# Will this change to a Trainium2 kernel pass its check?

The kernel runs 3 model parts in a row (bertl, olmo1, exaone) on the 8 cores of one Trainium2 chip. It is written with Tile and Bass and kept as a source tree under src/, which a build step joins into one file. The check builds it, runs it in the instruction-level simulator with the race detector on, and compares the outputs with a reference. The source before the change passes.

## The change

~~~diff
--- a/src/common/arena.py
+++ b/src/common/arena.py
@@ -5,7 +5,7 @@
 END = WORK + 78592
 SIZE = {BF: 2, F32: 4}
 CONSTANTS = {
-    "tab": (0, [128, 612], BF),
+    "tab": (0, [128, 560], BF),
     "ones_f": (1248, [128, 128], F32),
     "ones_h": (1760, [128, 2, 128], BF),
     "eps": (2272, [128, 2], F32),
@@ -13,6 +13,7 @@
     "b_raw": (2656, [70, 128], BF),
     "scaled_bq": (2912, [128, 2], F32),
     "y0": (3072, [128, 8, 96], BF),
+    "prod": (3072, [64, 4, 8, 4], F32),
     "y0_rows": (4608, [96, 1024], BF),
     "trig": (6656, [128, 2, 512], BF),
     "o_vec": (8704, [128, 32], F32),
@@ -24,7 +25,7 @@
     "one_col": (11168, [128, 1], F32),
 }
 BERTL = {
-    "tab_f": (53248, [128, 612], F32),
+    "tab_f": (53248, [128, 560], F32),
     "xb": (0, [128, 3, 1024], BF),
     "xo": (8704, [96, 1024], BF),
     "xt": (10752, [128, 8, 384], BF),
@@ -105,16 +106,15 @@
     "qf_sq": (48320, [128, 48], F32),
     "root3": (48512, [128, 2, 48], F32),
     "qr": (48896, [128, 5, 16], BF),
-    "qp": (49056, [128, 8, 4, 16], BF),
-    "stat3": (50688, [64, 8], F32),
-    "prod": (50816, [64, 4, 16], F32),
+    "qp": (49056, [128, 4, 2, 8, 4], BF),
+    "stat3": (50688, [128, 8], F32),
     "vn": (51072, [16, 64], BF),
     "d3e": (61440, [128, 8, 256], BF),
-    "p3": (65536, [64, 1024], BF),
-    "pt3": (67584, [128, 8, 64], BF),
-    "diag": (68608, [64, 16, 64], F32),
-    "mix3": (72704, [64, 64], F32),
-    "mix3e": (72960, [64, 4, 64], BF),
+    "p3": (65536, [128, 1024], BF),
+    "pt3": (67584, [128, 8, 128], BF),
+    "diag": (69632, [128, 4, 64], F32),
+    "mix3": (72704, [128, 64], F32),
+    "mix3e": (72960, [128, 4, 64], BF),
     "mt3": (73472, [128, 2, 16], BF),
     "sq3": (73536, [128, 16, 16], F32),
     "part3": (74560, [128, 16], F32),
@@ -128,8 +128,13 @@
     "gate3": (78336, [128, 4, 16], F32),
     "one_row": (67712, [1, 128], F32),
 }
-def share(k, a, b):
-    return k.span[a][0] < k.span[b][1] and k.span[b][0] < k.span[a][1]
+def kin(k, name):
+    found, todo = {name}, [name]
+    while todo:
+        lo, hi = k.span[todo.pop()]
+        todo += (new := {n for n, (a, b) in k.span.items() if a < hi and lo < b} - found)
+        found |= new
+    return found
 def place(k):
     nc = k.nc
     base = (nc.sbuf_base + 31) // 32 * 32
--- a/src/common/tables.py
+++ b/src/common/tables.py
@@ -1,12 +1,9 @@
 import numpy as np
 I = np.arange(128)
-HB = np.arange(64)
-def pair_columns():
-    a = np.zeros((128, 8, 16))
-    for j in range(8):
-        a[:64, j, 2 * j] = 1.0
-        a[64:, j, 2 * j + 1] = 1.0
-    return a.reshape(128, 128)
+D64 = np.arange(64)
+USED, SEQ, HEAD = I % 32 < 16, I // 32 * 4 + I % 32 // 4, I % 4
+def rows(table):
+    return table * USED[:, None]
 def rotation(width):
     a, half = np.zeros((128, 128)), width // 2
     for base in range(0, 128, width):
@@ -19,7 +16,7 @@
     d = np.arange(32)
     for which, lo in enumerate((0, 64, 0)):
         for base in (0, 64):
-            plain[lo + HB, which, base + HB] = 1.0
+            plain[lo + D64, which, base + D64] = 1.0
             rot[lo + d + 32, which, base + d] = -1.0
             rot[lo + d, which, base + d + 32] = 1.0
     return plain.reshape(128, 384), rot.reshape(128, 384)
@@ -28,10 +25,11 @@
     "causal": np.where(I[None, :] > I[:, None], -1e30, 0.0),
     "rot128": rotation(128),
     "sum16": I[:, None] % 16 == np.arange(16)[None, :],
-    "pair": pair_columns(),
-    "same_b": HB[:, None] % 16 == np.arange(16)[None, :],
-    "same_h": HB[:, None] // 16 == np.arange(4)[None, :],
-    "spread_b": np.arange(16)[:, None] == HB[None, :] % 16,
+    "pair": (2 * (np.arange(8) // 4)[None, :] + (I // 64)[:, None] == np.arange(8)[None, :] % 4),
+    "same_b": rows(SEQ[:, None] == np.arange(16)[None, :]),
+    "same_h": rows(HEAD[:, None] == np.arange(4)[None, :]),
+    "own": rows(SEQ[:, None] % 4 == np.arange(4)[None, :]),
+    "spread_b": rows(SEQ[:, None] == np.arange(16)[None, :]).T,
 }
 EXACT = {
     "mean64": (I[:, None] // 64 == I[None, :] // 64) / 64.0,
--- a/src/exaone/query.py
+++ b/src/exaone/query.py
@@ -1,7 +1,7 @@
 from src.common.banks import emptied, filled, work
 from src.common.exchange import ARRIVED, gather
 from src.common.norms import rsqrt
-from src.common.kit import ACT, ALU, EXP_LN, over_tiles
+from src.common.kit import ACT, ALU, EXP_LN
 from src.common.stream import fetched, rows_view, slot
 from src.exaone import plan
 from src.exaone.config import EPS
@@ -31,6 +31,8 @@
         mm = k.pe.matmul(k.bank[b][:16, :64], x[:, m, :], wkv[:, 1, m, :], start=m == 0, stop=m == 15)
     mm.then_inc(k.ready[b])
     b, r = work(u)
+    k.dve.memset(k.t["qp"][:, :, :, 4:, :], 0.0)
+    k.dve.memset(k.t["prod"][:, :, 4:, :], 0.0)
     k.dve.memset(k.t["qf"][:, 2], 0.0).then_inc(k.sem("e_qf"))
     k.dve.wait_ge(k.sem("e_qf"), 1)
     k.dve.wait_ge(*filled(k, work, u))
@@ -65,8 +67,10 @@
     k.dve.tensor_copy(qr[:, :4].rearrange("p (t h) b -> p h t b", h=2), ps[:, :4].rearrange("p (h t) b -> p h t b", h=2))
     k.dve.tensor_copy(qr[:, 4], ps[:, 4]).then_inc(k.free[b])
     k.dve.wait_ge(*emptied(k, work, base("rotate")))
-    pair = k.tab["pair"].rearrange("p (j b) -> p j b", j=8)
-    blocks = [128, 8, 4, 16]
-    k.dve.tensor_tensor(k.t["qp"][:], qr[:, :4].unsqueeze(1).to_broadcast(blocks), pair.unsqueeze(2).to_broadcast(blocks), ALU.mult).then_inc(k.sem("e_qp"))
-    k.dve.tensor_tensor(k.t["prod"][:], qr[:64, :4], over_tiles(qr[:64, 4], 4), ALU.mult).then_inc(k.sem("e_qp"))
+    grouped = qr[:, :4].rearrange("p h (g b) -> p g b h", g=4)
+    for jj in range(2):
+        mask = k.tab["pair"][:, jj * 4 : jj * 4 + 4].unsqueeze(1).unsqueeze(3).to_broadcast([128, 4, 4, 4])
+        k.dve.tensor_tensor(k.t["qp"][:, :, jj, :4, :], grouped, mask, ALU.mult).then_inc(k.sem("e_qp"))
+    key = qr[:64, 4].rearrange("p (g b) -> p g b", g=4).unsqueeze(3).to_broadcast([64, 4, 4, 4])
+    k.dve.tensor_tensor(k.t["prod"][:, :, :4, :], grouped[:64], key, ALU.mult).then_inc(k.sem("e_qp"))
 
--- a/src/exaone/softmax.py
+++ b/src/exaone/softmax.py
@@ -7,30 +7,32 @@
     return k.t["stat3"][:, c : c + 1]
 def score(k):
     u = base("score", ring=2)
-    k.pe.wait_ge(k.sem("e_qp"), 2)
+    k.pe.wait_ge(k.sem("e_qp"), 3)
     b, r = work(base("score"))
     k.pe.wait_ge(k.free[b], r)
-    k.pe.matmul(k.bank[b][:64, :1], k.t["prod"][:].rearrange("p h b -> p (h b)"), k.t["one_col"][:64, :], start=True, stop=True).then_inc(k.ready[b])
+    k.pe.matmul(k.bank[b][:, :1], k.t["prod"][:].rearrange("p g b h -> p (g b h)"), k.t["one_col"][:64, :], start=True, stop=True).then_inc(k.ready[b])
     for z in range(2):
         b, r = hold(u + z)
         k.pe.wait_ge(k.free[b], r)
-        for j in range(8):
-            mm = k.pe.matmul(k.bank[b][:64, :], k.t["qp"][:, j].rearrange("p h b -> p (h b)"), k.t["kt"][:, j, z * 512 : z * 512 + 512], start=j == 0, stop=j == 7)
+        for jj in range(2):
+            for g in range(4):
+                q = k.t["qp"][:, g, jj].rearrange("p b h -> p (b h)")
+                mm = k.pe.matmul(k.bank[b][32 * g : 32 * g + 32, :], q, k.t["kt"][:, 2 * g + jj, z * 512 : z * 512 + 512], start=jj == 0, stop=jj == 1)
         mm.then_inc(k.ready[b])
     new, rn = work(base("score"))
-    both = k.psum[:64, hold(u)[0] * 512 : hold(u)[0] * 512 + 1024]
+    both = k.psum[:, hold(u)[0] * 512 : hold(u)[0] * 512 + 1024]
     for z in range(2):
         k.dve.wait_ge(*filled(k, hold, u + z))
     k.dve.tensor_reduce(col(k, MAX), both, X, ALU.max).then_inc(k.sem("e_soft"))
     k.dve.wait_ge(k.sem("e_soft"), 1)
     k.dve.wait_ge(k.ready[new], rn + 1)
-    k.dve.tensor_scalar(col(k, BIAS), col(k, MAX), k.bank[new][:64, :1], -SCALE, ALU.max, ALU.mult).then_inc(k.sem("e_soft"))
+    k.dve.tensor_scalar(col(k, BIAS), col(k, MAX), k.bank[new][:, :1], -SCALE, ALU.max, ALU.mult).then_inc(k.sem("e_soft"))
     k.act.preload_act_table_set(EXP_LN)
     k.act.wait_ge(k.sem("e_soft"), 2)
     for z in range(2):
         b, r = hold(u + z)
-        k.act.activation(k.t["p3"][:, z * 512 : z * 512 + 512], k.bank[b][:64, :], ACT.Exp, bias=col(k, BIAS), scale=SCALE, accum_out=col(k, SUM0 + z)).then_inc(k.free[b])
-    k.act.activation(col(k, NEW), k.bank[new][:64, :1], ACT.Exp, bias=col(k, BIAS), scale=SCALE).then_inc(k.free[new])
+        k.act.activation(k.t["p3"][:, z * 512 : z * 512 + 512], k.bank[b], ACT.Exp, bias=col(k, BIAS), scale=SCALE, accum_out=col(k, SUM0 + z)).then_inc(k.free[b])
+    k.act.activation(col(k, NEW), k.bank[new][:, :1], ACT.Exp, bias=col(k, BIAS), scale=SCALE).then_inc(k.free[new])
     k.dve.wait_ge(*emptied(k, work, base("score")))
     k.dve.tensor_scalar(col(k, TOTAL), col(k, SUM0), col(k, SUM1), col(k, NEW), ALU.add, ALU.add).then_inc(k.sem("e_soft"))
     k.dve.wait_ge(k.sem("e_soft"), 3)
@@ -42,8 +44,8 @@
         k.pe.wait_ge(*emptied(k, hold, u + z))
     k.pe.wait_ge(k.free[b], r)
     for a in range(8):
-        last = k.pe.transpose(half_words(k, b)[:, a * 64 : a * 64 + 64], k.t["p3"][:, a * 128 : a * 128 + 128], k.tab["ident"][:64, :64])
+        last = k.pe.transpose(half_words(k, b)[:, a * 128 : a * 128 + 128], k.t["p3"][:, a * 128 : a * 128 + 128], k.tab["ident"])
     last.then_inc(k.ready[b])
     k.dve.wait_ge(k.ready[b], r + 1)
-    k.dve.tensor_copy(k.t["pt3"][:], half_words(k, b)[:, :512].rearrange("p (a c) -> p a c", a=8)).then_inc(k.free[b])
+    k.dve.tensor_copy(k.t["pt3"][:], half_words(k, b).rearrange("p (a c) -> p a c", a=8)).then_inc(k.free[b])
 
--- a/src/exaone/values.py
+++ b/src/exaone/values.py
@@ -1,45 +1,42 @@
-from src.common.banks import emptied, filled, hold, turn, work
+from src.common.banks import emptied, turn, work
 from src.common.kit import ALU, X, over_tiles, over_tokens
 from src.common.stream import fetched, slot
 from src.exaone import plan
 from src.exaone.softmax import INV, NEW, col
 from src.order import base
 def mix(k):
-    u = base("mix3", ring=2)
+    u = base("mix3")
     k.pe.wait_ge(*emptied(k, turn, base("weights", ring=1)))
     k.pe.wait_ge(*emptied(k, work, base("project") + 1))
-    b, r = work(base("mix3"))
+    b, r = work(u)
     k.pe.wait_ge(k.free[b], r)
-    k.pe.matmul(k.bank[b][:64, :64], k.tab["spread_b"][:16, :], k.t["vn"][:], start=True, stop=True).then_inc(k.ready[b])
+    k.pe.matmul(k.bank[b][:, :64], k.tab["spread_b"][:16, :], k.t["vn"][:], start=True, stop=True).then_inc(k.ready[b])
     for z in range(2):
         fetched(k, k.pe, plan.N_V + z)
-        v = slot(k, plan.N_V + z).rearrange("p (b a d) -> p b a d", b=8, a=8)
-        b, r = hold(u + z)
-        k.pe.wait_ge(k.free[b], r)
-        for a in range(8):
-            mm = k.pe.matmul(k.bank[b][:64, :], k.t["pt3"][:, a, :], v[:, :, a, :], start=a == 0, stop=a == 7)
-        mm.then_inc(k.ready[b])
-    diag, own = k.t["diag"], k.tab["same_b"][:64, :]
-    for z in range(2):
-        b, r = hold(u + z)
-        k.dve.wait_ge(*filled(k, hold, u + z))
-        k.dve.tensor_tensor(diag[:, 8 * z : 8 * z + 8], k.bank[b][:64, :].rearrange("p (b d) -> p b d", b=8), over_tokens(own[:, 8 * z : 8 * z + 8], 64), ALU.mult).then_inc(k.free[b])
-    for z in range(2):
-        k.dve.wait_ge(*emptied(k, hold, u + z))
-    k.dve.tensor_reduce(k.t["mix3"][:], diag[:].rearrange("p b d -> p d b"), X, ALU.add).then_inc(k.sem("e_mix"))
-    b, r = work(base("mix3"))
+    b, r = work(u + 1)
+    k.pe.wait_ge(k.free[b], r)
+    for a in range(8):
+        for g in range(4):
+            v = slot(k, plan.N_V + g // 2).rearrange("p (b a d) -> p b a d", b=8, a=8)[:, g % 2 * 4 : g % 2 * 4 + 4, a, :]
+            mm = k.pe.matmul(k.bank[b][32 * g : 32 * g + 32, :256], k.t["pt3"][:, a, 32 * g : 32 * g + 32], v, start=a == 0, stop=a == 7)
+    mm.then_inc(k.ready[b])
+    k.dve.wait_ge(k.ready[b], r + 1)
+    k.dve.tensor_tensor(k.t["diag"][:], k.bank[b][:, :256].rearrange("p (b d) -> p b d", b=4), over_tokens(k.tab["own"], 64), ALU.mult).then_inc(k.free[b])
+    k.dve.wait_ge(k.free[b], r + 1)
+    k.dve.tensor_reduce(k.t["mix3"][:], k.t["diag"][:].rearrange("p b d -> p d b"), X, ALU.add).then_inc(k.sem("e_mix"))
+    b, r = work(u)
     k.dve.wait_ge(k.sem("e_mix"), 1)
     k.dve.wait_ge(k.ready[b], r + 1)
-    k.dve.scalar_tensor_tensor(k.t["mix3"][:], k.bank[b][:64, :64], col(k, NEW), k.t["mix3"][:], ALU.mult, ALU.add).then_inc(k.free[b])
-    k.dve.wait_ge(*emptied(k, work, base("mix3")))
+    k.dve.scalar_tensor_tensor(k.t["mix3"][:], k.bank[b][:, :64], col(k, NEW), k.t["mix3"][:], ALU.mult, ALU.add).then_inc(k.free[b])
+    k.dve.wait_ge(k.free[b], r + 1)
     k.dve.wait_ge(k.sem("e_soft"), 4)
-    k.dve.scalar_tensor_tensor(k.t["mix3e"][:], over_tiles(k.t["mix3"][:], 4), col(k, INV), over_tokens(k.tab["same_h"][:64, :], 64), ALU.mult, ALU.mult).then_inc(k.sem("e_mix"))
+    k.dve.scalar_tensor_tensor(k.t["mix3e"][:], over_tiles(k.t["mix3"][:], 4), col(k, INV), over_tokens(k.tab["same_h"], 64), ALU.mult, ALU.mult).then_inc(k.sem("e_mix"))
 def mixed(k):
     b, r = work(base("mixed"))
     k.pe.wait_ge(k.sem("e_mix"), 2)
     k.pe.wait_ge(k.free[b], r)
     for z in range(2):
-        mm = k.pe.matmul(k.bank[b][:, z * 16 : z * 16 + 16], k.t["mix3e"][:, 2 * z : 2 * z + 2, :], k.tab["same_b"][:64, :], start=True, stop=True)
+        mm = k.pe.matmul(k.bank[b][:, z * 16 : z * 16 + 16], k.t["mix3e"][:, 2 * z : 2 * z + 2, :], k.tab["same_b"], start=True, stop=True)
     mm.then_inc(k.ready[b])
     k.dve.wait_ge(k.ready[b], r + 1)
     k.dve.tensor_copy(k.t["mt3"][:], k.bank[b][:, :32].rearrange("p (z b) -> p z b", z=2)).then_inc(k.free[b])
--- a/src/order.py
+++ b/src/order.py
@@ -21,7 +21,7 @@
 ORDER = MIDDLE + LAST
 USES = {"scores": (1, 0, 0), "weigh": (0, 0, 0), "turned": (0, 1, 0), "mix": (0, 0, 1), "op": (1, 0, 0), "sum": (1, 0, 0), "mean": (0, 0, 1), "scale": (0, 0, 1)}
 USES |= {"keys": (0, 1, 0), "gate": (1, 0, 0), "up": (0, 0, 0), "down": (1, 0, 0), "red": (1, 0, 0), "rows": (0, 2, 0), "hand_over": (0, 0, 0)}
-USES |= {"project": (2, 0, 0), "head_norm": (1, 0, 0), "rotate": (1, 0, 0), "score": (1, 0, 2), "weights": (0, 1, 0), "mix3": (1, 0, 2), "mixed": (1, 0, 0)}
+USES |= {"project": (2, 0, 0), "head_norm": (1, 0, 0), "rotate": (1, 0, 0), "score": (1, 0, 2), "weights": (0, 1, 0), "mix3": (2, 0, 0), "mixed": (1, 0, 0)}
 USES |= {"o3": (1, 0, 0), "x31": (1, 0, 0), "x31_norm": (1, 0, 0), "gu3": (1, 0, 0), "d3": (1, 0, 0), "fin": (1, 0, 0), "fin_norm": (1, 0, 0), "fin_rows": (0, 2, 0)}
 BASE = {}
 _at = (plan.W_END, plan.T_END, plan.L_END)
--- a/src/schedule.py
+++ b/src/schedule.py
@@ -59,8 +59,9 @@
     done = {(k.sem("r_y0"), AT_RANK0): [k.dram["y0"][:, :]], (k.sem("y0_own"), 16): [k.dram["y0"][:, :]], (k.sem("end"), 1): [k.psum[:]]}
     for t in range(4):
         done[k.sem(f"rows_own{t}"), 1] = [k.t[f"rows{t}"][:]]
+    kin = {n: arena.kin(k, n) for n in ends}
     for name, tensor in k.t.items():
-        end = ends.get(name) or next((ends[n] for n in ends if arena.share(k, n, name)), (k.sem("end"), 1))
+        end = ends.get(name) or next((ends[n] for n in kin if name in kin[n]), (k.sem("end"), 1))
         done.setdefault(end, []).append(tensor[:])
     return done
 def body(k, pid):
~~~

## Review

The diff places prod at byte 3072, over y0, moves diag to 69632, widens p3, pt3 and stat3, and replaces share by kin. This look at arena.py starts from those hunks: which tiles hold the same words as prod and pt3?

~~~text
$ cat -n src/common/arena.py | sed -n '1,80p'
1	from src.common.kit import BF, F32
2	SLOTS, SLOT = 15, 8192
3	CONST, RING = 0, 11264
4	WORK = RING + SLOTS * SLOT
5	END = WORK + 78592
6	SIZE = {BF: 2, F32: 4}
7	CONSTANTS = {
8	    "tab": (0, [128, 612], BF),
9	    "ones_f": (1248, [128, 128], F32),
10	    "ones_h": (1760, [128, 2, 128], BF),
11	    "eps": (2272, [128, 2], F32),
12	    "b_vec": (2304, [128, 70], F32),
13	    "b_raw": (2656, [70, 128], BF),
14	    "scaled_bq": (2912, [128, 2], F32),
15	    "y0": (3072, [128, 8, 96], BF),
16	    "y0_rows": (4608, [96, 1024], BF),
17	    "trig": (6656, [128, 2, 512], BF),
18	    "o_vec": (8704, [128, 32], F32),
19	    "e_vec": (8832, [128, 32], F32),
20	    "e_gain": (8960, [128, 2], F32),
21	    "turn": (8992, [128, 3, 128], F32),
22	    "mean64": (10528, [128, 128], F32),
23	    "hid3": (11040, [128, 4, 16], BF),
24	    "one_col": (11168, [128, 1], F32),
25	}
26	BERTL = {
27	    "tab_f": (53248, [128, 612], F32),
28	    "xb": (0, [128, 3, 1024], BF),
29	    "xo": (8704, [96, 1024], BF),
30	    "xt": (10752, [128, 8, 384], BF),
31	    "xot": (16896, [128, 8, 96], BF),
32	    "q": (18432, [128, 2, 384], BF),
33	    "k": (19968, [128, 2, 384], BF),
34	    "v": (21504, [128, 3, 256], BF),
35	    "p": (23040, [128, 4, 384], BF),
36	    "pt0": (26112, [128, 2, 3, 384], BF),
37	    "pt1": (53248, [128, 2, 3, 384], BF),
38	    "stat": (30720, [128, 3, 12], F32),
39	    "mix": (30880, [128, 8, 2, 3, 16], BF),
40	    "mixr": (32416, [128, 8, 96], BF),
41	    "x1": (33952, [128, 8, 96], F32),
42	    "sq": (37024, [128, 8, 96], BF),
43	    "rstd": (38560, [128, 2, 96], F32),
44	    "h1": (39328, [128, 8, 96], BF),
45	    "x1n": (40864, [128, 8, 96], F32),
46	    "hid": (43936, [128, 2, 16, 96], BF),
47	    "h1_peer": (10752, [128, 8, 96], BF),
48	    "y_peer": (12288, [128, 8, 96], BF),
49	    "y_part": (68608, [128, 8, 96], BF),
50	    "y": (50080, [128, 8, 96], F32),
51	}
52	OLMO1 = {
53	    "nt": (0, [128, 8, 8, 64], BF),
54	    "nord": (8192, [128, 8, 512], BF),
55	    "ab": (16384, [128, 2, 2, 512], BF),
56	    "diag_g": (18432, [128, 16, 128], BF),
57	    "q2": (20480, [128, 2, 512], BF),
58	    "k2": (22528, [128, 2, 512], BF),
59	    "v2": (24576, [128, 4, 256], BF),
60	    "p2": (26624, [128, 4, 512], BF),
61	    "pt2": (30720, [128, 2, 1280], BF),
62	    "n0": (53248, [128, 8, 64], F32),
63	    "n0_sq": (55296, [128, 8, 64], BF),
64	    "nb": (56320, [128, 8, 64], BF),
65	    "root2": (50176, [128, 2, 64], F32),
66	    "o_raw": (57856, [32, 128], BF),
67	    "trig_raw": (58112, [128, 2, 4, 2, 64], BF),
68	    "fsum": (60416, [128, 2, 96], F32),
69	    "stat2": (50688, [128, 3, 8], F32),
70	    "part_o0": (16384, [128, 2048], BF),
71	    "part_o1": (8192, [128, 2048], BF),
72	    "recv_o0": (39936, [128, 2048], BF),
73	    "recv_o1": (44032, [128, 2048], BF),
74	    "recv_o2": (61440, [128, 2048], BF),
75	    "recv_o3": (65536, [128, 2048], BF),
76	    "ht0": (0, [128, 8, 16, 32], BF),
77	    "ht1": (8192, [128, 8, 16, 32], BF),
78	    "hid2": (16384, [128, 8, 256], BF),
79	    "gate": (20480, [128, 2, 256], F32),
80	    "recv": (22528, [128, 2, 2048], BF),
~~~

Lines 15 and 16 put y0 at bytes 3072 to 4608, and line 75 puts recv_o3 from 65536. The spans of the EXAONE tiles were not shown yet. This look at the rest of arena.py asks which tiles cover bytes 49056, 67584 and 69632 in the working area, and how place and share compute spans.

~~~text
$ cat -n src/common/arena.py | sed -n '81,160p'
81	    "part": (30720, [128, 2048], BF),
82	    "x2": (35840, [128, 16, 64], F32),
83	    "c2": (53248, [128, 2, 16, 32], F32),
84	    "sq2": (57344, [128, 2, 16, 32], BF),
85	    "hb": (59392, [128, 2, 16, 32], BF),
86	    "mix2": (48128, [128, 2, 512], BF),
87	    "y1t": (51200, [128, 4, 16, 16], BF),
88	    "rows0": (53248, [128, 2048], BF),
89	    "rows1": (57344, [128, 2048], BF),
90	    "rows2": (0, [128, 2048], BF),
91	    "rows3": (4096, [128, 2048], BF),
92	    "kt": (61440, [128, 8, 1024], BF),
93	    "ones_g": (77824, [128, 128], F32),
94	}
95	EXAONE = {
96	    "dup": (61440, [128, 2, 3, 128], F32),
97	    "cs_raw": (64512, [1, 2, 32], BF),
98	    "cs": (64640, [1, 2, 128], F32),
99	    "e_raw": (65664, [32, 128], BF),
100	    "gain_raw": (65920, [2, 2, 64], BF),
101	    "turn_sin": (66176, [128, 3, 128], F32),
102	    "x3e": (39936, [128, 8, 256], BF),
103	    "o3e": (44032, [128, 8, 256], BF),
104	    "qf": (48128, [128, 3, 16], F32),
105	    "qf_sq": (48320, [128, 48], F32),
106	    "root3": (48512, [128, 2, 48], F32),
107	    "qr": (48896, [128, 5, 16], BF),
108	    "qp": (49056, [128, 8, 4, 16], BF),
109	    "stat3": (50688, [64, 8], F32),
110	    "prod": (50816, [64, 4, 16], F32),
111	    "vn": (51072, [16, 64], BF),
112	    "d3e": (61440, [128, 8, 256], BF),
113	    "p3": (65536, [64, 1024], BF),
114	    "pt3": (67584, [128, 8, 64], BF),
115	    "diag": (68608, [64, 16, 64], F32),
116	    "mix3": (72704, [64, 64], F32),
117	    "mix3e": (72960, [64, 4, 64], BF),
118	    "mt3": (73472, [128, 2, 16], BF),
119	    "sq3": (73536, [128, 16, 16], F32),
120	    "part3": (74560, [128, 16], F32),
121	    "t3": (74624, [128, 16, 16], F32),
122	    "x31": (75648, [128, 16, 16], F32),
123	    "x31b": (76672, [128, 16, 16], BF),
124	    "o3m": (77184, [128, 256], BF),
125	    "d3m": (65536, [128, 256], BF),
126	    "y2": (66048, [128, 16, 16], BF),
127	    "y2_rows": (68608, [16, 2048], BF),
128	    "gate3": (78336, [128, 4, 16], F32),
129	    "one_row": (67712, [1, 128], F32),
130	}
131	def share(k, a, b):
132	    return k.span[a][0] < k.span[b][1] and k.span[b][0] < k.span[a][1]
133	def place(k):
134	    nc = k.nc
135	    base = (nc.sbuf_base + 31) // 32 * 32
136	    slab = nc.alloc_sbuf_tensor("slab", [128, END // 4], F32)
137	    areas = [(CONST, RING, CONSTANTS), (WORK, END, BERTL), (WORK, END, OLMO1), (WORK, END, EXAONE)]
138	    areas.append((RING, WORK, {f"slot{i}": (i * SLOT, [128, SLOT // 2], BF) for i in range(SLOTS)}))
139	    for start, end, plan in areas:
140	        for name, (at, shape, dtype) in plan.items():
141	            size = SIZE[dtype]
142	            for n in shape[1:]:
143	                size *= n
144	            assert start + at + size <= end, name
145	            k.span[name] = (start + at, start + at + size)
146	            k.t[name] = nc.alloc_sbuf_tensor_at(name, shape, dtype, offset=base + start + at)
~~~

Lines 86, 92 and 129 show mix2 ends at 50176 (48128 + 2048) over qf and qp, kt runs 61440 to 77824 over p3, pt3 and diag, and one_row lies in pt3. Open hazards: prod over y0, qp over mix2, reuse of kt, end semaphores under kin. What does schedule.py do with ends and done?

~~~text
$ cat -n src/schedule.py | sed -n '1,80p'
1	from concourse import mybir
2	from src.bertl import attention as b_attention
3	from src.bertl import ffn as b_ffn
4	from src.bertl import loads as b_loads
5	from src.bertl import norm_a as b_norm_a
6	from src.bertl import norm_m as b_norm_m
7	from src.bertl import oproj as b_oproj
8	from src.bertl import plan as b_plan
9	from src.bertl import qkv as b_qkv
10	from src.bertl import rows as b_rows
11	from src.bertl import turn_x as b_turn_x
12	from src.bertl.config import OWN, PEER, VEC_ROWS
13	from src.bertl.config import VECTORS as B_VECTORS
14	from src.bertl.config import tensors as b_tensors
15	from src.common import arena, banks, constants, stream
16	from src.common.exchange import ARRIVED, AT_RANK0, SENT, rows_sent
17	from src.common.kit import BF, CORES, Kit
18	from src.exaone import ffn as e_ffn
19	from src.exaone import final as e_final
20	from src.exaone import keys as e_keys
21	from src.exaone import loads as e_loads
22	from src.exaone import project_out as e_out
23	from src.exaone import query as e_query
24	from src.exaone import setup as e_setup
25	from src.exaone import softmax as e_softmax
26	from src.exaone import values as e_values
27	from src.olmo1 import attention as o_attention
28	from src.olmo1 import down as o_down
29	from src.olmo1 import fold as o_fold
30	from src.olmo1 import gate_up as o_gate_up
31	from src.olmo1 import handoff as o_handoff
32	from src.olmo1 import loads as o_loads
33	from src.olmo1 import norm_m as o_norm_m
34	from src.olmo1 import oproj as o_oproj
35	from src.olmo1 import plan as o_plan
36	from src.olmo1 import qkv as o_qkv
37	from src.olmo1 import reduce as o_reduce
38	from src.olmo1 import trig as o_trig
39	from src.olmo1.config import tensors as o_tensors
40	from src.order import ORDER
41	def run(tc, ins, outs):
42	    k = Kit(tc, ins, outs)
43	    nc = tc.nc
44	    arena.place(k)
45	    banks.place(k)
46	    pid = k.sp.partition_id()
47	    k.dram["y0"] = nc.dram_tensor("y0_rows_dram", [768, 1024], BF)
48	    with tc.tile_critical(name="layers", done=finished(k)):
49	        body(k, pid)
50	    for arm in tc.SwitchCoreId([mybir.EngineType.SP], n=128):
51	        if arm.logical % CORES == 0:
52	            nc.sync.dma_start(out=outs[0][:, :], in_=k.dram["y0"][:, :])
53	            for t in range(4):
54	                if t == 3:
55	                    nc.sync.dma_start(out=outs[2][:, :], in_=k.t["y2_rows"][:])
56	                nc.sync.dma_start(out=outs[1][t * 128 : t * 128 + 128, :], in_=k.t[f"rows{t}"][:])
57	def finished(k):
58	    ends = {f"rows{t}": (k.sem(f"r_y1_{t}"), AT_RANK0) for t in range(4)} | {"y2_rows": (k.sem("y2_done"), 1)}
59	    done = {(k.sem("r_y0"), AT_RANK0): [k.dram["y0"][:, :]], (k.sem("y0_own"), 16): [k.dram["y0"][:, :]], (k.sem("end"), 1): [k.psum[:]]}
60	    for t in range(4):
61	        done[k.sem(f"rows_own{t}"), 1] = [k.t[f"rows{t}"][:]]
62	    for name, tensor in k.t.items():
63	        end = ends.get(name) or next((ends[n] for n in ends if arena.share(k, n, name)), (k.sem("end"), 1))
64	        done.setdefault(end, []).append(tensor[:])
65	    return done
66	def body(k, pid):
67	    constants.fetch(k)
68	    constants.fetch_rows(k, k.act, k.t["b_raw"], [b_tensors(k)[n] for n in B_VECTORS], "b_vec_in")
69	    k.pool.wait_ge(k.sem("full1"), 32)
70	    constants.fetch_rows(k, k.pool, k.t["o_raw"], [o_tensors(k)[n] for n in ("g_a", "g_m")], "o_vec_in")
71	    o_loads.fetch_small(k)
72	    e_loads.fetch_small(k)
73	    loads = b_loads.weight_loads(k) + o_loads.weight_loads(k, e_loads.keys(k)) + e_loads.weight_loads(k)
74	    stream_loads(k, loads, pid)
75	    bertl(k)
76	    olmo1(k)
77	    for step in ORDER:
78	        STEPS[step[0]](k, *step[1:])
79	    end(k)
80	def stream_loads(k, loads, pid):
~~~

Lines 58 to 65 give each rows tile two end semaphores (lines 60 and 61 add rows_own) and every other placed tile one; after the critical block, lines 52 to 56 read rows tiles, y2_rows and dram y0; kin can alter which end semaphore a tile outside ends gets. The prod and qp hunks raise: who reads or writes y0, mix2, y1t and the renamed HB, share, or the semaphore e_qp?

~~~text
$ grep -rnE 't\["(y0|mix2|y1t|qp|prod|qf|one_row|nb|part2|stat3)"\]|\bHB\b|arena\.share|"e_qp"|"e_qf"|"e_mix"|"e_soft"|^def rows|"(same_b|same_h|spread_b|pair)"' src
src/olmo1/reduce.py:14:    k.dve.tensor_tensor(k.t["y1t"][:, t], ps, k.t["x2"][:, :, t * 16 : t * 16 + 16], ALU.add).then_inc(k.free[b])
src/olmo1/reduce.py:18:def rows(k, t):
src/olmo1/reduce.py:26:            last = k.pe.transpose(half_words(k, b)[:16, m * 128 : m * 128 + 128], k.t["y1t"][:, t, 8 * z + m, :], k.tab["ident"])
src/olmo1/handoff.py:8:    y0, n0, root = k.t["y0"][:, :, 32:96], k.t["n0"], k.t["root2"]
src/olmo1/handoff.py:19:    k.dve.tensor_tensor(k.t["nb"][:], n0[:], over_tiles(root[:, 1, :], 8), ALU.mult).then_inc(k.sem("o_nb"))
src/olmo1/handoff.py:21:    gather(k, k.t["nt"][:].rearrange("p s m c -> p s (m c)"), k.t["nb"][:].rearrange("p m c -> p (m c)"), "r_o_n", "R p f -> S p R f")
src/olmo1/attention.py:59:    k.act.copy(k.t["mix2"][:, j, half * 256 : half * 256 + 256], k.bank[b][:, :256]).then_inc(k.free[b])
src/olmo1/oproj.py:16:        mm = k.pe.matmul(k.bank[b], k.t["mix2"][:, j, t * 128 : t * 128 + 128], w[:, j, n * 512 : n * 512 + 512], start=j == 0, stop=j == 1)
src/olmo1/oproj.py:40:    res = k.t["y0"][:, :, 32 + t * 16 : 48 + t * 16].unsqueeze(1).to_broadcast([128, 2, 8, 16])
src/bertl/norm_m.py:19:            k.dve.tensor_scalar(k.t["y0"][:, m, :], y[:, m, :], g, b, ALU.mult, ALU.add).then_inc(k.sem("b_y0"))
src/bertl/norm_m.py:21:            k.act.activation(k.t["y0"][:, m, :], y[:, m, :], ACT.Identity, bias=b, scale=g).then_inc(k.sem("b_y0"))
src/bertl/rows.py:10:        last = k.pe.transpose(out[:96, m * 128 : m * 128 + 128], k.t["y0"][:, m, :], k.tab["ident"])
src/schedule.py:63:        end = ends.get(name) or next((ends[n] for n in ends if arena.share(k, n, name)), (k.sem("end"), 1))
src/common/stream.py:9:def rows_view(s, rows, cols):
src/common/tables.py:3:HB = np.arange(64)
src/common/tables.py:22:            plain[lo + HB, which, base + HB] = 1.0
src/common/tables.py:31:    "pair": pair_columns(),
src/common/tables.py:32:    "same_b": HB[:, None] % 16 == np.arange(16)[None, :],
src/common/tables.py:33:    "same_h": HB[:, None] // 16 == np.arange(4)[None, :],
src/common/tables.py:34:    "spread_b": np.arange(16)[:, None] == HB[None, :] % 16,
src/common/constants.py:16:    k.dve.memset(k.t["one_row"][:], 1.0)
src/common/exchange.py:24:def rows_sent(k, sends):
src/exaone/query.py:11:    gather(k, k.t["x3e"][:], k.t["y1t"][:, 0].rearrange("p m c -> p (m c)"), "r_e_x", "R p f -> S p R f")
src/exaone/query.py:12:def rows_in(k):
src/exaone/query.py:34:    k.dve.memset(k.t["qf"][:, 2], 0.0).then_inc(k.sem("e_qf"))
src/exaone/query.py:35:    k.dve.wait_ge(k.sem("e_qf"), 1)
src/exaone/query.py:37:    k.dve.tensor_copy(k.t["qf"][:, :2].rearrange("p h b -> p (h b)"), k.bank[b][:, :32])
src/exaone/query.py:38:    k.dve.tensor_copy(k.t["qf"][:64, 2], k.bank[b][:64, 32:48]).then_inc(k.free[b])
src/exaone/query.py:43:    qf, root = k.t["qf"][:].rearrange("p h b -> p (h b)"), k.t["root3"]
src/exaone/query.py:53:    k.dve.tensor_tensor(qf, qf, root[:, 1], ALU.mult).then_inc(k.sem("e_qf"))
src/exaone/query.py:58:    k.pe.wait_ge(k.sem("e_qf"), 2)
src/exaone/query.py:61:        k.pe.matmul(ps[:, 2 * par : 2 * par + 2, :], k.t["turn"][:, par, :], k.t["qf"][:, :2], start=True, stop=True)
src/exaone/query.py:62:    k.pe.matmul(ps[:, 4, :], k.t["turn"][:, 2, :], k.t["qf"][:, 2], start=True, stop=True).then_inc(k.ready[b])
src/exaone/query.py:68:    pair = k.tab["pair"].rearrange("p (j b) -> p j b", j=8)
src/exaone/query.py:70:    k.dve.tensor_tensor(k.t["qp"][:], qr[:, :4].unsqueeze(1).to_broadcast(blocks), pair.unsqueeze(2).to_broadcast(blocks), ALU.mult).then_inc(k.sem("e_qp"))
src/exaone/query.py:71:    k.dve.tensor_tensor(k.t["prod"][:], qr[:64, :4], over_tiles(qr[:64, 4], 4), ALU.mult).then_inc(k.sem("e_qp"))
src/exaone/final.py:10:def rows(k):
src/exaone/values.py:13:    k.pe.matmul(k.bank[b][:64, :64], k.tab["spread_b"][:16, :], k.t["vn"][:], start=True, stop=True).then_inc(k.ready[b])
src/exaone/values.py:22:    diag, own = k.t["diag"], k.tab["same_b"][:64, :]
src/exaone/values.py:29:    k.dve.tensor_reduce(k.t["mix3"][:], diag[:].rearrange("p b d -> p d b"), X, ALU.add).then_inc(k.sem("e_mix"))
(57 lines in all)
~~~

The grep answered: oproj.py lines 16 and 40 read mix2 and y0, rows.py line 10 and handoff.py line 8 read y0, and e_qp has no third user outside query.py in the printed part of 57. The new memsets run before the wait of their step, so ORDER and BASE decide. Where does order.py put project, score and mix3?

~~~text
$ cat -n src/order.py | sed -n '1,60p'
1	from src.olmo1 import plan
2	def attention():
3	    ops = [("op", t, n) for t in range(2) for n in range(4)]
4	    out = []
5	    for i in range(13):
6	        out += [("scores", i)] * (i < 8) + [("weigh", i - 1)] * (1 <= i < 9) + [("turned", i - 3)] * (3 <= i < 11)
7	        if i == 8:
8	            out += [("mix", 0, 0), ("mix", 0, 1)]
9	        out += ops[2 * (i - 9) : 2 * (i - 8)] if i > 8 else []
10	    return out + [("mix", 1, 0), ("mix", 1, 1)]
11	def ops(t):
12	    return [("op", t, n) for n in range(4)]
13	MIDDLE = attention() + ops(2) + ops(3) + [("sum", 0), ("sum", 1), ("mean", 0), ("scale", 0)]
14	MIDDLE += [("sum", 2), ("sum", 3), ("mean", 1), ("keys", 0), ("keys", 1), ("scale", 1), ("keys", 2), ("keys", 3)]
15	G = [[(z, 1, i) for z in ("gate", "up")] for i in range(8)]
16	D = [[("down", t, n) for n in range(4)] for t in range(4)]
17	LAST = [(z, 0, i) for i in range(8) for z in ("gate", "up")] + D[0] + D[1] + [("red", 0), ("hand_over",), *G[0], ("rows", 0), *G[1], G[2][0]]
18	LAST += [("project",), G[2][1], ("head_norm",), G[3][0], ("rotate",), G[3][1], ("score",), G[4][0], ("red", 1), G[4][1], ("weights",), ("rows", 1), ("mix3",)]
19	LAST += [*G[5], ("mixed",), ("o3",), *G[6], *G[7], D[2][0], ("x31",), D[2][1], ("x31_norm",), *D[2][2:], ("gu3",), D[3][0], ("d3",), *D[3][1:]]
20	LAST += [("red", 2), ("rows", 2), ("fin",), ("fin_norm",), ("red", 3), ("rows", 3), ("fin_rows",)]
21	ORDER = MIDDLE + LAST
22	USES = {"scores": (1, 0, 0), "weigh": (0, 0, 0), "turned": (0, 1, 0), "mix": (0, 0, 1), "op": (1, 0, 0), "sum": (1, 0, 0), "mean": (0, 0, 1), "scale": (0, 0, 1)}
23	USES |= {"keys": (0, 1, 0), "gate": (1, 0, 0), "up": (0, 0, 0), "down": (1, 0, 0), "red": (1, 0, 0), "rows": (0, 2, 0), "hand_over": (0, 0, 0)}
24	USES |= {"project": (2, 0, 0), "head_norm": (1, 0, 0), "rotate": (1, 0, 0), "score": (1, 0, 2), "weights": (0, 1, 0), "mix3": (1, 0, 2), "mixed": (1, 0, 0)}
25	USES |= {"o3": (1, 0, 0), "x31": (1, 0, 0), "x31_norm": (1, 0, 0), "gu3": (1, 0, 0), "d3": (1, 0, 0), "fin": (1, 0, 0), "fin_norm": (1, 0, 0), "fin_rows": (0, 2, 0)}
26	BASE = {}
27	_at = (plan.W_END, plan.T_END, plan.L_END)
28	for _step in ORDER:
29	    BASE[_step] = _at
30	    _at = tuple(x + y for x, y in zip(_at, USES[_step[0]]))
31	def base(*step, ring=0):
32	    return BASE[step][ring]
~~~

Lines 17 to 24 place project after every op, sum and red 0, and give mix3 one work bank and two hold banks, the change two work banks and no hold. The bank moves in values.py raise: who outside values.py ties a slot release or a wait to hold?

~~~text
$ grep -rnE 'base\("(mix3|score|weights|mixed|o3|project|fin|scale|mean)"|\bhold\b|def (work|turn|hold|emptied|filled|slot|fetched|half_words|place)|\.span|N_V|N_K\b|qp"|over_tiles =|def over_|banks\[|RINGS?' src
src/olmo1/norm_m.py:2:from src.common.banks import emptied, hold, work
src/olmo1/norm_m.py:9:    x, u = k.t["x2"][:, :, half * 32 : half * 32 + 32], base("mean", half, ring=2)
src/olmo1/norm_m.py:17:    u, u_mean = base("scale", half, ring=2), base("mean", half, ring=2)
src/olmo1/norm_m.py:18:    norms.deviation(k, c, k.t["sq2"][:, half], root, k.t["ones_h"][:, 1, :], k.t["eps"][:, EPS : EPS + 1], 16, 32, u, plan.NTH + 1 + half, emptied(k, hold, u_mean))
src/olmo1/handoff.py:2:from src.common.banks import emptied, hold
src/olmo1/handoff.py:11:    b, r = hold(plan.L_NORM)
src/olmo1/handoff.py:17:    norms.deviation(k, n0[:], k.t["n0_sq"][:], root, ones, k.t["eps"][:, EPS : EPS + 1], 8, TOK, plan.L_NORM + 1, plan.NTH, emptied(k, hold, plan.L_NORM))
src/olmo1/attention.py:1:from src.common.banks import emptied, filled, half_words, hold, turn, work
src/olmo1/attention.py:31:def turned(k, u):
src/olmo1/attention.py:48:    b, r = hold(base("mix", half, j, ring=2))
src/olmo1/oproj.py:1:from src.common.banks import emptied, hold, work
src/olmo1/oproj.py:12:            k.pe.wait_ge(*emptied(k, hold, base("mix", t // 2, j, ring=2)))
src/bertl/norm_m.py:4:from src.common.banks import emptied, hold
src/bertl/norm_m.py:11:    norms.deviation(k, y[:], k.t["sq"][:], root, k.t["ones_h"][:, 0, :], k.t["eps"][:, EPS : EPS + 1], 8, TOK, plan.L_NORM_M + 1, 1, emptied(k, hold, plan.L_NORM_M))
src/bertl/norm_a.py:4:from src.common.banks import emptied, hold
src/bertl/norm_a.py:10:    norms.deviation(k, x1[:], k.t["sq"][:], root, k.t["ones_h"][:, 0, :], k.t["eps"][:, EPS : EPS + 1], 8, TOK, plan.L_NORM_A + 1, 0, emptied(k, hold, plan.L_NORM_A), warm=6)
src/bertl/plan.py:21:N_QK, N_V, N_O, N_UP, N_DOWN = 0, 1, 2, 4, 8
src/bertl/attention.py:3:from src.common.banks import emptied, filled, hold, turn, work
src/bertl/attention.py:40:    b, r = hold(plan.L_MIX + j)
src/bertl/attention.py:81:    b, r = hold(plan.L_MIX + j)
src/bertl/ffn.py:4:from src.common.banks import emptied, hold, keep_warm, turn, work
src/bertl/ffn.py:37:    ring, u = ((hold, plan.L_DOWN), (turn, plan.T_DOWN))[who]
src/bertl/ffn.py:71:        b, r = hold(plan.L_DOWN + m // 4)
src/bertl/loads.py:4:from src.common.banks import filled, hold, work
src/bertl/loads.py:12:    v, src = rows_view(slot(k, plan.N_V), 8, 256), w["w_v"].rearrange("(p m) n -> p m n", p=128)
src/bertl/loads.py:19:        out.append(block(k, plan.N_DOWN + q, w["w_down"][q * 512 : q * 512 + 512, :], 4, 1024, filled(k, hold, plan.L_DOWN + 1)))
src/bertl/qkv.py:24:    xt, wv = k.t["xt"], rows_view(slot(k, plan.N_V), 8, 256)
src/bertl/qkv.py:25:    fetched(k, k.pe, plan.N_V)
src/bertl/oproj.py:4:from src.common.banks import emptied, hold, keep_warm, work
src/bertl/oproj.py:10:        b, r = hold(plan.L_MIX + j)
src/common/kit.py:12:        self.t, self.span, self.dram, self.named = {}, {}, {}, {}
src/common/kit.py:17:def over_tiles(ap, n):
src/common/kit.py:20:def over_tokens(ap, n):
src/common/arena.py:3:CONST, RING = 0, 11264
src/common/arena.py:4:WORK = RING + SLOTS * SLOT
src/common/arena.py:108:    "qp": (49056, [128, 8, 4, 16], BF),
src/common/arena.py:132:    return k.span[a][0] < k.span[b][1] and k.span[b][0] < k.span[a][1]
src/common/arena.py:133:def place(k):
src/common/arena.py:137:    areas = [(CONST, RING, CONSTANTS), (WORK, END, BERTL), (WORK, END, OLMO1), (WORK, END, EXAONE)]
src/common/arena.py:138:    areas.append((RING, WORK, {f"slot{i}": (i * SLOT, [128, SLOT // 2], BF) for i in range(SLOTS)}))
(93 lines in all)
~~~

Those 40 of 93 lines show hold users in norm_m.py, handoff.py, attention.py and oproj.py, and did not reach banks.py, the EXAONE loads or their waits. The hunks in values.py drop hold uses. How does banks.py map use numbers to banks, rounds, waits and half_words?

~~~text
$ grep -rnE . src/common/banks.py
1:from src.common.kit import BF, F32
2:WORK, TURN, HOLD = (0, 1, 2, 3), (4, 5), (6, 7)
3:def work(u):
4:    return WORK[u % 4], u // 4
5:def turn(u):
6:    return TURN[u % 2], u // 2
7:def hold(u):
8:    return HOLD[u % 2], u // 2
9:def place(k):
10:    k.psum = k.nc.alloc_psum_tensor("psum", [128, 4096], F32)
11:    k.bank = [k.psum[:, b * 512 : b * 512 + 512] for b in range(8)]
12:    k.ready = [k.sem(f"ready{b}") for b in range(8)]
13:    k.free = [k.sem(f"free{b}") for b in range(8)]
14:def half_words(k, b):
15:    return k.bank[b].bitcast(BF)
16:def keep_warm(k, b, n):
17:    for _ in range(n):
18:        k.pe.matmul(k.bank[b], k.tab["ident"], k.t["tab"][:, :512], start=True, stop=True)
19:def filled(k, ring, u):
20:    b, r = ring(u)
21:    return k.ready[b], r + 1
22:def emptied(k, ring, u):
23:    b, r = ring(u)
24:    return k.free[b], r + 1
~~~

Lines 2 to 24 show work cycles banks 0 to 3 in rounds of four, hold banks 6 and 7, and waits at round plus one, so mix3 as work u and u plus 1 has distinct banks. The new mix no longer fills hold. Does exaone/loads.py release the slots of values or later loads by a hold count of mix3?

~~~text
$ grep -rnE . src/exaone/loads.py
1:from src.bertl import plan as early
2:from src.common.banks import filled, turn
3:from src.common.constants import fetch_rows
4:from src.common.stream import Load, block, slot
5:from src.common.tables import KEPT
6:from src.exaone import plan
7:from src.exaone.config import tensors
8:from src.olmo1 import plan as before
9:from src.order import base
10:def cache(k, n, past, release):
11:    out = []
12:    for z in range(2):
13:        v = slot(k, n + z).rearrange("p (b a d) -> p b a d", b=8, a=8)
14:        src = past[z * 8 : z * 8 + 8, 0].rearrange("b (p a) d -> p b a d", a=8)
15:        out.append(Load([(v[:, :4], src[:, :4]), (v[:, 4:], src[:, 4:])], release[z]))
16:    return out
17:def keys(k):
18:    return cache(k, before.N_KEYS, tensors(k)["k_past"], [filled(k, turn, base("keys", 3, ring=1)), filled(k, turn, early.T_KEYS + 3)])
19:def weight_loads(k):
20:    w = tensors(k)
21:    out = [block(k, plan.N_Q, w["w_q"], 16, 256, None)]
22:    kv = slot(k, plan.N_KV)[:, :2048].rearrange("p (z m n) -> p z m n", z=2, m=16)
23:    out.append(Load([(kv[:, z], w[n].rearrange("(m p) n -> p m n", p=128)) for z, n in enumerate(("w_k", "w_v"))], None))
24:    out += cache(k, plan.N_V, w["v_past"], (None, None))
25:    out.append(block(k, plan.N_O, w["w_o"], 2, 2048, None))
26:    for q in range(2):
27:        for z, n in enumerate(("w_gate", "w_up")):
28:            out.append(block(k, plan.N_GU + 2 * q + z, w[n][:, q * 256 : q * 256 + 256], 16, 256, None))
29:    for i in range(2):
30:        out.append(block(k, plan.N_DOWN + i, w["w_down"][i * 256 : i * 256 + 256, :], 2, 2048, None))
31:    return out
32:def fetch_small(k):
33:    w, small = tensors(k), k.sem("e_small_in")
34:    table = k.nc.inline_tensor(KEPT)
35:    k.pool.dma_start(out=k.t["mean64"][:], in_=table[:, :128]).then_inc(small, 16)
36:    k.pool.dma_start(out=k.t["dup"][:], in_=table[:, 128:].rearrange("p (a w c) -> p a w c", a=2, w=3)).then_inc(small, 16)
37:    for z, n in enumerate(("cos", "sin")):
38:        k.pool.dma_start(out=k.t["cs_raw"][0:1, z, :], in_=w[n][0:1, :]).then_inc(small, 16)
39:    for z, n in enumerate(("g_qn", "g_kn")):
40:        for a in range(2):
(43 lines in all)
~~~

Lines 24 to 30 of exaone/loads.py give the value loads and the following weight loads release None, so none of these loads names a mix3 bank. Open: the matmuls of softmax.py and values.py now write 32-row parts at 32*g of one bank with interleaved start flags. What does bass.py say of output partition and start?

~~~text
$ grep -rnE 'tile_position|quadrant|zero.?region|partition offset|start partition|start_partition|base.partition|accumulation group' lib/concourse/bass.py
(library or docs, not printed)
~~~

That grep in bass.py did not show the rule for plain output. For the same hunks in softmax.py and values.py, what do the docs say on PE tile positions, column groups, and what start clears?

~~~text
$ grep -rnE 'tile_position|[cC]olumn.?group|col_grp|col_group|has_written|pending.zero|start.{0,12}(clear|overwrit|zero)|partition.{0,30}(0, ?32, ?64|multiple of 32)' docs
(library or docs, not printed)
~~~

The documents on 02-psum.md lines 14 to 173 say start clears per bank and 32-row quadrant, so the four interleaved groups do not clear each other; 01-tensor-engine.md lines 385 to 431 mention tiles running together and a reorder window. Does the last matmul's increment cover earlier ones on other column tiles?

~~~text
$ cat -n docs/trainium-docs/engines/01-tensor-engine.md | sed -n '384,436p'
(library or docs, not printed)
~~~

Line 405 of that page has matmuls finish in program order in its traces; line 406 adds that for tiles of unequal length the profiler's estimates leave this order, while a single increment, placed on the final one, nevertheless came after all of them. One increment on the last column tile thus covers the group of equal matmuls here. Still open is prod over y0, whose late reader is oproj.py line 40. Which engine uses res there, into what tile, and does red wait on the DVE before project?

~~~text
$ grep -rnE '\bres\b|"x2"|"y1t"|"y0"|dve\.wait_ge.*(filled|ready|"r_|emptied)|act\.(copy|activation).*(x2|y0)' src/olmo1
src/olmo1/norm_m.py:9:    x, u = k.t["x2"][:, :, half * 32 : half * 32 + 32], base("mean", half, ring=2)
src/olmo1/norm_m.py:11:        k.dve.wait_ge(*emptied(k, work, base("sum", t)))
src/olmo1/trig.py:13:    k.dve.wait_ge(*filled(k, turn, plan.T_TRIG))
src/olmo1/reduce.py:12:    k.dve.wait_ge(k.ready[b], r + 1)
src/olmo1/reduce.py:14:    k.dve.tensor_tensor(k.t["y1t"][:, t], ps, k.t["x2"][:, :, t * 16 : t * 16 + 16], ALU.add).then_inc(k.free[b])
src/olmo1/reduce.py:26:            last = k.pe.transpose(half_words(k, b)[:16, m * 128 : m * 128 + 128], k.t["y1t"][:, t, 8 * z + m, :], k.tab["ident"])
src/olmo1/handoff.py:8:    y0, n0, root = k.t["y0"][:, :, 32:96], k.t["n0"], k.t["root2"]
src/olmo1/fold.py:7:    k.dve.wait_ge(*emptied(k, turn, plan.T_VEC))
src/olmo1/attention.py:17:    k.dve.wait_ge(k.ready[b], r + 1)
src/olmo1/attention.py:26:    k.dve.wait_ge(*emptied(k, work, base("scores", u)))
src/olmo1/attention.py:59:    k.act.copy(k.t["mix2"][:, j, half * 256 : half * 256 + 256], k.bank[b][:, :256]).then_inc(k.free[b])
src/olmo1/qkv.py:17:    k.dve.wait_ge(k.sem("r_o_n"), ARRIVED)
src/olmo1/qkv.py:18:    k.dve.wait_ge(*emptied(k, turn, plan.T_TRIG))
src/olmo1/qkv.py:37:    k.dve.wait_ge(*filled(k, work, AT[name]))
src/olmo1/qkv.py:39:        k.dve.wait_ge(*filled(k, work, AT["r" + PAIRS[i - 2]]))
src/olmo1/oproj.py:38:    k.dve.wait_ge(k.ready[b], r + 1)
src/olmo1/oproj.py:40:    res = k.t["y0"][:, :, 32 + t * 16 : 48 + t * 16].unsqueeze(1).to_broadcast([128, 2, 8, 16])
src/olmo1/oproj.py:41:    k.dve.tensor_tensor(k.t["x2"][:, :, t * 16 : t * 16 + 16].rearrange("p (z m) c -> p z m c", z=2), ps, res, ALU.add).then_inc(k.free[b])
~~~

The last lines answered: oproj.py line 41 reads y0 on the DVE, frees a bank, and norm_m.py line 11 makes the DVE wait for that; reduce.py lines 12 to 14 follow on the same engine. Memset rank, the table packing and the end semaphores inside Tile were not read.

## Verdict

1. The change groups four sequences into each 32-row part of a bank, gives mix3 two work banks, moves prod over y0 and replaces share by kin.
2. prod (3072 to 3584) against y0: oproj.py 38 to 41 reads y0 on the DVE into x2; norm_m.py 11 waits on the DVE for the sum banks, and order.py 13 to 21 puts every sum before project. The transposes of rows.py 10 stand earlier on the PE, likely covered by later waits for the PE. Closed.
3. qp (49056 to 49568) against mix2: oproj.py 16 reads it on the PE; the wait of oproj.py 38 covers every op before project. The new size also stays clear of y1t at 51200.
4. p3, pt3 and diag lie in kt (61440 to 77824); the waits on both score banks, then on weights and mix3, follow the last kt read. Closed.
5. Interleaved start flags: the PSUM page clears per bank and 32-row quadrant, and one increment on the last of these equal matmuls suffices (lines 405 and 406 of the tensor engine page). Closed.
6. Banks: banks.py 2 to 24 maps use numbers to banks and rounds; loads.py 24 names no release. e_qp reaches 3, matching its wait. Closed.
7. kin: rows tiles and y2_rows keep their own ends (schedule.py 58, 63), and lines 52 to 56 read only these and dram y0. Tile's side was not read; likely harmless.
8. Still open, weighed as small: the five-dimensional memset of qp and the packing of tables.

Forecast: passes.

## The check

~~~text
tile_stack_bertl_olmo1_exaone.py: 47 modules, 1812 lines
Relative error of output 0 in the simulator: 3.034e-03
Relative error of output 1 in the simulator: 5.762e-03
Relative error of output 2 in the simulator: 8.779e-03
1 passed
~~~

## What the pass rests on

The run passed with errors of 3.034e-03, 5.762e-03 and 8.779e-03, which shows no cause by itself. The candidate guard is the count 3 on e_qp in score, since query.py now increments it three times and the last increment belongs to prod. A search of the docs for RaceCondition follows.

~~~text
$ grep -rnE 'RaceCondition|race.detect|potentially conflicting|detect_race|happens.before' docs
(library or docs, not printed)
~~~

The e_qp wait stands in the hunk of softmax.py: what else stands ahead of the matmul on prod on the PE, and does another wait there cover the third increment of query.py?

~~~text
$ cat -n src/exaone/softmax.py | sed -n '1,52p'
1	from src.common.banks import emptied, filled, half_words, hold, turn, work
2	from src.common.kit import ACT, ALU, EXP_LN, X
3	from src.exaone.config import SCALE
4	from src.order import base
5	MAX, BIAS, SUM0, SUM1, NEW, TOTAL, INV = range(7)
6	def col(k, c):
7	    return k.t["stat3"][:, c : c + 1]
8	def score(k):
9	    u = base("score", ring=2)
10	    k.pe.wait_ge(k.sem("e_qp"), 3)
11	    b, r = work(base("score"))
12	    k.pe.wait_ge(k.free[b], r)
13	    k.pe.matmul(k.bank[b][:, :1], k.t["prod"][:].rearrange("p g b h -> p (g b h)"), k.t["one_col"][:64, :], start=True, stop=True).then_inc(k.ready[b])
14	    for z in range(2):
15	        b, r = hold(u + z)
16	        k.pe.wait_ge(k.free[b], r)
17	        for jj in range(2):
18	            for g in range(4):
19	                q = k.t["qp"][:, g, jj].rearrange("p b h -> p (b h)")
20	                mm = k.pe.matmul(k.bank[b][32 * g : 32 * g + 32, :], q, k.t["kt"][:, 2 * g + jj, z * 512 : z * 512 + 512], start=jj == 0, stop=jj == 1)
21	        mm.then_inc(k.ready[b])
22	    new, rn = work(base("score"))
23	    both = k.psum[:, hold(u)[0] * 512 : hold(u)[0] * 512 + 1024]
24	    for z in range(2):
25	        k.dve.wait_ge(*filled(k, hold, u + z))
26	    k.dve.tensor_reduce(col(k, MAX), both, X, ALU.max).then_inc(k.sem("e_soft"))
27	    k.dve.wait_ge(k.sem("e_soft"), 1)
28	    k.dve.wait_ge(k.ready[new], rn + 1)
29	    k.dve.tensor_scalar(col(k, BIAS), col(k, MAX), k.bank[new][:, :1], -SCALE, ALU.max, ALU.mult).then_inc(k.sem("e_soft"))
30	    k.act.preload_act_table_set(EXP_LN)
31	    k.act.wait_ge(k.sem("e_soft"), 2)
32	    for z in range(2):
33	        b, r = hold(u + z)
34	        k.act.activation(k.t["p3"][:, z * 512 : z * 512 + 512], k.bank[b], ACT.Exp, bias=col(k, BIAS), scale=SCALE, accum_out=col(k, SUM0 + z)).then_inc(k.free[b])
35	    k.act.activation(col(k, NEW), k.bank[new][:, :1], ACT.Exp, bias=col(k, BIAS), scale=SCALE).then_inc(k.free[new])
36	    k.dve.wait_ge(*emptied(k, work, base("score")))
37	    k.dve.tensor_scalar(col(k, TOTAL), col(k, SUM0), col(k, SUM1), col(k, NEW), ALU.add, ALU.add).then_inc(k.sem("e_soft"))
38	    k.dve.wait_ge(k.sem("e_soft"), 3)
39	    k.dve.reciprocal(col(k, INV), col(k, TOTAL)).then_inc(k.sem("e_soft"))
40	def weights(k):
41	    b, r = turn(base("weights", ring=1))
42	    u = base("score", ring=2)
43	    for z in range(2):
44	        k.pe.wait_ge(*emptied(k, hold, u + z))
45	    k.pe.wait_ge(k.free[b], r)
46	    for a in range(8):
47	        last = k.pe.transpose(half_words(k, b)[:, a * 128 : a * 128 + 128], k.t["p3"][:, a * 128 : a * 128 + 128], k.tab["ident"])
48	    last.then_inc(k.ready[b])
49	    k.dve.wait_ge(k.ready[b], r + 1)
50	    k.dve.tensor_copy(k.t["pt3"][:], half_words(k, b).rearrange("p (a c) -> p a c", a=8)).then_inc(k.free[b])
~~~

Line 10 of softmax.py is the one wait there on e_qp, and line 12 waits for an older round of a work bank. Between rotate and score stands an up step: does the PE wait in gate_up.py on anything the DVE does after prod?

~~~text
$ grep -rnE '^def |wait_ge|then_inc|matmul|work\(|emptied|filled' src/olmo1/gate_up.py
1:from src.common.banks import emptied, work
7:def gate(k, half, i):
8:    b, r = work(base("gate", half, i))
9:    k.pe.wait_ge(k.free[b], r)
11:        k.pe.wait_ge(k.sem(f"r_o_h{half}"), ARRIVED)
13:def project(k, half, i, z, ps):
19:        mm = k.pe.matmul(ps[:, z * 256 : z * 256 + 256], w[:, m, i % 2 * 128 : i % 2 * 128 + 128], x[:, m], start=m == 0, stop=m == 15)
21:def up(k, half, i):
22:    b, r = work(base("gate", half, i))
24:    project(k, half, i, 1, ps).then_inc(k.ready[b])
26:    k.act.wait_ge(k.ready[b], r + 1)
28:        k.act.wait_ge(*emptied(k, work, base("gate", (n - 2) // 8, (n - 2) % 8)))
29:    k.act.activation(k.t["gate"][:, n % 2, :], ps[:, :256], ACT.Silu).then_inc(k.sem("o_gate"))
31:        k.dve.wait_ge(k.sem("o_mid_sent2"), 16)
32:    k.dve.wait_ge(k.sem("o_gate"), n + 1)
33:    k.dve.tensor_tensor(k.t["hid2"][:, i, :], k.t["gate"][:, n % 2, :], ps[:, 256:], ALU.mult).then_inc(k.free[b])
~~~

The changed query.py lines follow from the e_qp hunk: in which order do the three increments stand, and does anything after prod on the DVE signal the PE before score?

~~~text
$ cat -n src/exaone/query.py | sed -n '20,77p'
20	    b, r = work(u)
21	    k.pe.wait_ge(k.free[b], r)
22	    for h in range(3):
23	        out = k.bank[b][:, h * 16 : h * 16 + 16] if h < 2 else k.bank[b][:64, 32:48]
24	        for m in range(16):
25	            w = wq[:, m, h * 128 : h * 128 + 128] if h < 2 else wkv[:, 0, m, :]
26	            mm = k.pe.matmul(out, w, x[:, m, :], start=m == 0, stop=m == 15)
27	    mm.then_inc(k.ready[b])
28	    b, r = work(u + 1)
29	    k.pe.wait_ge(k.free[b], r)
30	    for m in range(16):
31	        mm = k.pe.matmul(k.bank[b][:16, :64], x[:, m, :], wkv[:, 1, m, :], start=m == 0, stop=m == 15)
32	    mm.then_inc(k.ready[b])
33	    b, r = work(u)
34	    k.dve.memset(k.t["qp"][:, :, :, 4:, :], 0.0)
35	    k.dve.memset(k.t["prod"][:, :, 4:, :], 0.0)
36	    k.dve.memset(k.t["qf"][:, 2], 0.0).then_inc(k.sem("e_qf"))
37	    k.dve.wait_ge(k.sem("e_qf"), 1)
38	    k.dve.wait_ge(*filled(k, work, u))
39	    k.dve.tensor_copy(k.t["qf"][:, :2].rearrange("p h b -> p (h b)"), k.bank[b][:, :32])
40	    k.dve.tensor_copy(k.t["qf"][:64, 2], k.bank[b][:64, 32:48]).then_inc(k.free[b])
41	    b, r = work(u + 1)
42	    k.act.wait_ge(*filled(k, work, u + 1))
43	    k.act.copy(k.t["vn"][:], k.bank[b][:16, :64]).then_inc(k.free[b])
44	def head_norm(k):
45	    qf, root = k.t["qf"][:].rearrange("p h b -> p (h b)"), k.t["root3"]
46	    b, r = work(base("head_norm"))
47	    k.act.wait_ge(*emptied(k, work, base("project")))
48	    k.act.activation(k.t["qf_sq"][:], qf, ACT.Square).then_inc(k.sem("e_sq"))
49	    k.pe.wait_ge(k.sem("e_sq"), 1)
50	    k.pe.wait_ge(k.free[b], r)
51	    k.pe.matmul(k.bank[b][:, :48], k.t["mean64"][:], k.t["qf_sq"][:], start=True, stop=True).then_inc(k.ready[b])
52	    k.act.preload_act_table_set(EXP_LN)
53	    rsqrt(k, k.bank[b][:, :48], root[:, 0], root[:, 1], k.t["eps"][:, EPS : EPS + 1], (k.ready[b], r + 1), k.free[b], (k.free[b], r + 1), k.sem("e_root"))
54	    k.dve.wait_ge(k.sem("e_root"), 1)
55	    k.dve.tensor_tensor(qf, qf, root[:, 1], ALU.mult).then_inc(k.sem("e_qf"))
56	def rotate(k):
57	    b, r = work(base("rotate"))
58	    ps = k.bank[b][:, :80].rearrange("p (h b) -> p h b", h=5)
59	    k.pe.wait_ge(k.sem("e_turn"), 7)
60	    k.pe.wait_ge(k.sem("e_qf"), 2)
61	    k.pe.wait_ge(k.free[b], r)
62	    for par in range(2):
63	        k.pe.matmul(ps[:, 2 * par : 2 * par + 2, :], k.t["turn"][:, par, :], k.t["qf"][:, :2], start=True, stop=True)
64	    k.pe.matmul(ps[:, 4, :], k.t["turn"][:, 2, :], k.t["qf"][:, 2], start=True, stop=True).then_inc(k.ready[b])
65	    k.dve.wait_ge(k.ready[b], r + 1)
66	    qr = k.t["qr"]
67	    k.dve.tensor_copy(qr[:, :4].rearrange("p (t h) b -> p h t b", h=2), ps[:, :4].rearrange("p (h t) b -> p h t b", h=2))
68	    k.dve.tensor_copy(qr[:, 4], ps[:, 4]).then_inc(k.free[b])
69	    k.dve.wait_ge(*emptied(k, work, base("rotate")))
70	    grouped = qr[:, :4].rearrange("p h (g b) -> p g b h", g=4)
71	    for jj in range(2):
72	        mask = k.tab["pair"][:, jj * 4 : jj * 4 + 4].unsqueeze(1).unsqueeze(3).to_broadcast([128, 4, 4, 4])
73	        k.dve.tensor_tensor(k.t["qp"][:, :, jj, :4, :], grouped, mask, ALU.mult).then_inc(k.sem("e_qp"))
74	    key = qr[:64, 4].rearrange("p (g b) -> p g b", g=4).unsqueeze(3).to_broadcast([64, 4, 4, 4])
75	    k.dve.tensor_tensor(k.t["prod"][:, :, :4, :], grouped[:64], key, ALU.mult).then_inc(k.sem("e_qp"))
~~~

The gate_up.py lines 21 to 26 give up a PE matmul group through project, whose lines are printed only in part, and query.py lines 71 to 75 put prod third on e_qp after two qp halves. Nothing printed between them orders the PE after prod. With the count at 2, does the check still see the read of prod in score as ordered?

The count 3 in softmax.py line 10 holds the PE until the DVE has written both halves of qp and then prod, whose increment is the third at query.py line 75. With the count 2 the two halves of qp are covered, and the matmul of softmax.py line 13 reads prod with no order after that last DVE write. The up step between them keeps the PE busy, so the bytes are likely in place and the values right, and the race detector should report a RaceCondition on prod between PE and DVE.

~~~diff
--- a/src/exaone/softmax.py
+++ b/src/exaone/softmax.py
@@ -7,7 +7,7 @@
     return k.t["stat3"][:, c : c + 1]
 def score(k):
     u = base("score", ring=2)
-    k.pe.wait_ge(k.sem("e_qp"), 3)
+    k.pe.wait_ge(k.sem("e_qp"), 2)
     b, r = work(base("score"))
     k.pe.wait_ge(k.free[b], r)
     k.pe.matmul(k.bank[b][:, :1], k.t["prod"][:].rearrange("p g b h -> p (g b h)"), k.t["one_col"][:64, :], start=True, stop=True).then_inc(k.ready[b])
~~~

The check should fail with a data race: a RaceCondition on prod between the DVE tensor_tensor of query.py line 75 and the PE matmul of softmax.py line 13.

~~~text
tile_stack_bertl_olmo1_exaone.py: 47 modules, 1812 lines
E   concourse.bass_interp.WorkerRaceCondition: Worker process crashed during simulation: 1 (exit code 1), 2 (exit code 1), 3 (exit code 1), 4 (exit code 1), 5 (exit code 1), 6 (exit code 1), 7 (exit code 1), 8 (exit code 1)
E   Worker 1 raised bass_rust.RaceCondition: Single-core race (core 0)
E   READ(timed_kernel/prod_102) without proper synchronization with prior op WRITE(timed_kernel/prod_102) which is DVE instruction #223, but this READ is only synchronized with DVE instructions through #222.
E   Prior Instruction I-4557 : DVE TensorTensor out=[dt.float32@timed_kernel/prod_102_set:[[128, 64], [32, 4], [1, 16]]] in=[dt.bfloat16@timed_kernel/qr_188_set:[[80, 64], [1, 16], [16, 4]], dt.bfloat16@timed_kernel/qr_188_set+64:[[80, 64], [1, 16], [0, 4]]] op=AluOpType.mult  update:S[e_qp]++1 layer=timed_kernel
E   Current Instruction I-4582 :  PE Matmult wait:S[free1]>=30 out=[dt.float32@psum_set+512:[[4096, 128], [1, 1]]] in=[dt.float32@timed_kernel/one_col_111_set:[[1, 64], [1, 1]], dt.float32@timed_kernel/prod_102_set:[[128, 64], [1, 128]]] start_tensor_calc=True stop_tensor_calc=True tile_size=(64, 128) tile_position=(0, 0)  update:S[ready1]++1 layer=timed_kernel
E   Prior WRITE AP: PhysicalAccessPattern(ap=[[128, 64], [32, 4], [1, 16]], offset=0, dtype=dt.float32, dynamic_ap_info=None, memref='timed_kernel/prod_102', memsetref='timed_kernel/prod_102_set', shape_register=None, bass_ap=None)
E   Current READ AP: PhysicalAccessPattern(ap=[[128, 64], [1, 128]], offset=0, dtype=dt.float32, dynamic_ap_info=None, memref='timed_kernel/prod_102', memsetref='timed_kernel/prod_102_set', shape_register=None, bass_ap=None)
E   Shadow view of prior WRITE:1921
E   Shadow view of current READ:1923
E   Prior Instruction Traceback:
E     File "test_sim_stack_bertl_olmo1_exaone.py", line 1161, in test_tile_stack_bertl_olmo1_exaone
E       _rtest()
E     File "test_sim_stack_bertl_olmo1_exaone.py", line 867, in test_tile_stack_bertl_olmo1_exaone
E       _ret = tile_stack_bertl_olmo1_exaone_kernel(tc, ins, outs)
E     File "src/main.py:6, in tile_stack_bertl_olmo1_exaone_kernel
E       schedule__run(tc, ins, outs)
E     File "src/schedule.py:49, in schedule__run
E       schedule__body(k, pid)
E     File "src/schedule.py:79, in schedule__body
E       schedule__STEPS[step[0]](k, *step[1:])
E     File "src/exaone/query.py:75, in exaone_query__rotate
E       k.dve.tensor_tensor(k.t["prod"][:, :, :4, :], grouped[:64], key, common_kit__ALU.mult).then_inc(k.sem("e_qp"))
E   Current Instruction Traceback:
E     File "test_sim_stack_bertl_olmo1_exaone.py", line 1161, in test_tile_stack_bertl_olmo1_exaone
E       _rtest()
E     File "test_sim_stack_bertl_olmo1_exaone.py", line 867, in test_tile_stack_bertl_olmo1_exaone
E       _ret = tile_stack_bertl_olmo1_exaone_kernel(tc, ins, outs)
E     File "src/main.py:6, in tile_stack_bertl_olmo1_exaone_kernel
E       schedule__run(tc, ins, outs)
E     File "src/schedule.py:49, in schedule__run
E       schedule__body(k, pid)
E     File "src/schedule.py:79, in schedule__body
E       schedule__STEPS[step[0]](k, *step[1:])
E     File "src/exaone/softmax.py:13, in exaone_softmax__score
E       k.pe.matmul(k.bank[b][:, :1], k.t["prod"][:].rearrange("p g b h -> p (g b h)"), k.t["one_col"][:64, :], start=True, stop=True).then_inc(k.ready[b])
E   caused by RuntimeError: in instruction I-4582: OpDebugInfo(OpDebugInfoData { op_name: None, tensorizer_id: None, filename: Some("tile_stack_bertl_olmo1_exaone.py"), lineno: Some(1204), bass_funcname: Some("exaone_softmax__score"), kernel_name: Some("test_tile_stack_bertl_olmo1_exaone:timed_kernel"), 
E   (The other workers' errors are in this exception's `raised`, and on stderr.)
1 failed
~~~

## Why

In the changed kernel, rotate in src/exaone/query.py increments e_qp three times on the DVE: once for each half of qp, then once for prod. The PE wait in src/exaone/softmax.py line 10 asks for 3, so the matmul of line 13 reads prod after its last write. With only that count lowered to 2, worker 1 raised RaceCondition: the PE read of prod was synchronized with the DVE through instruction 222, while the write was 223. The runs do not isolate prod's place over y0, the regrouped matmuls and banks, or the end semaphores chosen by kin. Before the change and in the version that passed, score's count on e_qp equalled rotate's increments, prod's being the last; in the run with the count one short, the read of prod raced.

Read before the verdict: src/common/arena.py:1-80, src/common/arena.py:81-160, src/schedule.py:1-80, src/order.py:1-60, docs/trainium-docs/engines/01-tensor-engine.md:384-436.
